# Will this change to a Trainium2 kernel pass its check?

The kernel runs 3 model parts in a row (pythia, gemma, granited) on the 8 cores of one Trainium2 chip. It is written with Tile and Bass and kept as a source tree under src/, which a build step joins into one file. The check builds it, runs it in the instruction-level simulator with the race detector on, and compares the outputs with a reference. The source before the change passes.

## The change

~~~diff
--- a/src/common/exchange.py
+++ b/src/common/exchange.py
@@ -12,6 +12,7 @@
     buffers: dict
     arrivals: int
     counted: bool = False
+    wait: bool = False
     @property
     def slots(self):
         return self.arrivals + (IN_FLIGHT if self.counted else 0)
@@ -21,9 +22,9 @@
         self.sent = []
         self.seen = []
         self.windows = 0
-    def open(self, name, buffers, slots, counted=False):
+    def open(self, name, buffers, slots, counted=False, wait=False):
         self.windows += 1
-        return Window(self, name, buffers, slots, counted)
+        return Window(self, name, buffers, slots, counted, wait)
     def settle(self, left=0):
         while len(self.sent) > left:
             self.wait_sent(0)
@@ -36,13 +37,20 @@
         window.cc.wait_inc(slot, n, acquire_for_writing=[source], block_collective=True)
         window.free_sent.append(slot)
 class Window:
-    def __init__(self, exchange, name, buffers, slots, counted):
+    def __init__(self, exchange, name, buffers, slots, counted, wait):
         self.exchange, self.counted = exchange, counted
         every = [b[:] for b in buffers]
         sems = RING if exchange.windows == 1 else slots
-        with exchange.tc.collective(replica_groups=GROUP, sems=sems, shared_outs=every, stream=name) as cc:
-            cc.wait_entry_barrier(synchronizes=every)
-        self.cc, self.free, self.free_sent = cc, list(cc.sems)[-slots:], []
+        self.block = exchange.tc.collective(replica_groups=GROUP, sems=sems, shared_outs=every, stream=name)
+        self.cc = self.block.__enter__()
+        self.free, self.free_sent = list(self.cc.sems)[-slots:], []
+        if wait:
+            self.cc.wait_entry_barrier(synchronizes=every)
+            self.close()
+    def close(self):
+        if self.block:
+            self.block.__exit__(None, None, None)
+            self.block = None
     def slot(self):
         return self.free.pop(0)
     def sent_slot(self):
@@ -59,6 +67,7 @@
         inc = self.cc.remote_dma_broadcast_einops(
             out, in_, remote_sem=recv, local_sem=sent, sizes=sizes or None, **{form: pattern}
         )
+        self.close()
         self.exchange.seen.append(self.cc.wait_inc(recv, inc, acquire=[out]).ins)
         if self.counted:
             n = self.exchange.nc.gpsimd.remote_dma_broadcast_local_sem_inc
--- a/src/common/program.py
+++ b/src/common/program.py
@@ -48,5 +48,5 @@
         for buffer, (area, shape) in spec.buffers.items():
             self.t[buffer] = self.shelf(area).tile(buffer, shape, BF16, align=DMA_ALIGN)
         tiles = [*(self.t[buffer] for buffer in spec.buffers), *others]
-        setattr(self, name, self.exchange.open(f"{self.owner}_{name}", tiles, spec.slots, spec.counted))
+        setattr(self, name, self.exchange.open(f"{self.owner}_{name}", tiles, spec.slots, spec.counted, spec.wait))
 
--- a/src/gemma/loads.py
+++ b/src/gemma/loads.py
@@ -66,7 +66,7 @@
     yield gains(L)
     for g, tiles in enumerate(GATE_UP):
         for n in range(len(tiles)):
-            yield gate_up(L, g, n, per=(1, 2, 4)[g], pace=(6, 3, 6)[g])
+            yield gate_up(L, g, n, per=(1, 2, 5)[g], pace=3 if (g, n) == (1, 0) else 6)
     for late in range(2):
         for n in range(CORES // 2):
             yield w_down(L, late, n)
--- a/src/gemma/plan.py
+++ b/src/gemma/plan.py
@@ -19,7 +19,8 @@
     "w_gu0a": area(0, 9, "p_outb", "r0c"),
     "w_gu0b": area(9, 9, "p_outb", "r0c"),
     "w_gu0c": area(18, 9, "p_outb", "r0c"),
-    "w_gu1": area(28.5, 27, "p_tail", "r0e"),
+    "w_gu1a": area(28.5, 13.5, "p_tail", "r0e"),
+    "w_gu1b": area(42, 13.5, "p_tail", "r0e"),
     "w_gu2a": area(127.5, 7.5, "p_tail", "r1d"),
     "w_gu2b": area(142.5, 4.5, "p_tail", "r1d"),
     "w_gu2c": area(135, 7.5, "g_attn", "r1d"),
@@ -71,7 +72,7 @@
     "short_beside": banks(3, 1, "g_d0", "r2e"),
 }
 GATE_UP = (
-    ((0, 6, "w_gu0a"), (6, 12, "w_gu0b"), (12, 18, "w_gu0c")), ((0, 18, "w_gu1"),),
+    ((0, 6, "w_gu0a"), (6, 12, "w_gu0b"), (12, 18, "w_gu0c")), ((0, 9, "w_gu1a"), (9, 18, "w_gu1b")),
     ((0, 5, "w_gu2a"), (5, 8, "w_gu2b"), (8, 13, "w_gu2c"), (13, 18, "w_gu2d")),
 )
 SCRATCH = {
@@ -85,7 +86,7 @@
     "pair": Spec({
         "kv_all": ("kv_all", [P, NCH, 2, 2, TC]),
         "x_rows": ("x_rows", [P, NCH, DS]),
-    }, arrivals=2 * NCH, counted=True),
+    }, arrivals=2 * NCH, counted=True, wait=True),
     "rows": Spec({
         "recv_o0": ("recv_o0", [P, CORES, DS]),
         "h2T0": ("h2T0", [P, 1, CORES, DS]),
--- a/src/gemma/stage_attention.py
+++ b/src/gemma/stage_attention.py
@@ -20,11 +20,11 @@
     "load": lambda L: L.loads.some(1),
 }
 STEPS = """
-load rows tq0 qe0 tx10 xe10 tx11 xe11 tx12 xe12 k1 rk0 v1 tk0 ke0 kve1 kvx1 s0 th0 qa1 mm0 ex0 xr0 xr1 xr2 pn0 tp0 pe0 q1 a0 me0
+load load load load rows tq0 qe0 tx10 xe10 tx11 xe11 tx12 xe12 k1 rk0 v1 tk0 ke0 kve1 kvx1 s0 th0 qa1 mm0 ex0 xr0 xr1 xr2 pn0 tp0 pe0 q1 a0 me0
 rs2 rp2 rq1 o00 od00 o01 oc01 o02 od02 o03 oc03 px00 o04 od04 o05 oc05 o06 od06 o07 oc07 px01 add_one_to_gains
 tx20 xe20 tx21 xe21 tx22 xe22 enter_j tx30 xe30 k2 tx31 xe31 v2 kve2 kvx2 sq3 tx32 xe32 xr3 enter_k rk1 tq1 qe1 qa2 tk1 ke1
-q2 rq2 k3 ap0 ya0 yg0 rs3 rp3 v3 kve3 kvx3 ts0 ra0 rb0 s1 th1 x10 yc0 tq2 qe2 qa3 mm1 ex1 tz0 rc0 rd0 q3 rq3 enter_o h0
-th20 he0 hx0 late rk2 tk2 ke2 pn1 tp1 pe1 tq3 qe3 s2 th2 a1 me1 mm2 ex2 o10 od10 o11 oc11 o12 od12 o13 oc13 px10 pn2 tp2 pe2
+q2 rq2 k3 ap0 ya0 yg0 rs3 rp3 v3 kve3 kvx3 ts0 ra0 rb0 s1 th1 x10 yc0 tq2 qe2 qa3 mm1 ex1 rk2 q3 tz0 rc0 rd0 tk2 ke2 pn1 tp1 pe1 h0
+th20 he0 hx0 rq3 enter_o late tq3 qe3 s2 th2 a1 me1 mm2 ex2 o10 od10 o11 oc11 o12 od12 o13 oc13 px10 pn2 tp2 pe2
 o14 od14 o15 oc15 a2 me2 o16 od16 o17 oc17 px11 rk3 tk3 ke3 o20 od20 o21 oc21 o22 od22 o23 oc23 px20
 o24 od24 o25 oc25 o26 od26 o27 oc27 px21 s3 th3 mm3 ex3 pn3
 enter_mid w0 load_third g0 tp3 pe3 u0 gm0 a3 me3 w1 g1 ap1 ya1 yg1 u1 gm1 ts1 ra1 rb1 x11 yc1 o30 od30 o31 oc31 tz1 rc1 rd1
@@ -34,8 +34,10 @@
 """
 LAST = ("ts ra rb x1 yc", "tz rc rd h", "th2 he hx")
 def last_norms(L, n):
-    for name in LAST[n].split():
+    for name in LAST[n].split() if n < 3 else ():
         TABLE[name](L, NCH - 1)
+    for c in range(NCH) if n == 3 else ():
+        L.exchange.settle_key(("x1t", c))
 def enter_j(L):
     for c in range(3):
         L.exchange.settle_key(("x_rows", c))
@@ -45,10 +47,10 @@
     L.arena.enter("g_k")
 def enter_o(L):
     L.arena.enter("g_o")
-    L.loads.until("gate_up23")
 def load_third(L):
-    section = L.loads.until("w_down00")
+    section = L.loads.until("gate_up23")
     L.stream.hold_section(section, L.h2_arrived, "leave the DMA engines to the exchanges of the first chunk")
+    L.loads.until("w_down00")
 def enter_mid(L):
     for c in range(NCH):
         L.exchange.settle_key(("kv", c))
--- a/src/granited/plan.py
+++ b/src/granited/plan.py
@@ -47,6 +47,6 @@
         yield name, (f"gathered{n}", shape)
 WINDOWS = {
     "gathers0": Spec(dict(gathered(0, "mix xm hid xa")), 11, counted=True),
-    "gathers1": Spec(dict(gathered(1, "last")), 4, counted=True),
+    "gathers1": Spec(dict(gathered(1, "last")), 4, counted=True, wait=True),
 }
 
--- a/src/granited/stage_decoder.py
+++ b/src/granited/stage_decoder.py
@@ -9,8 +9,8 @@
 from src.granited.residual import Residual, first_x
 LN_EXP, TANH = "natural_log_exp_and_others", "gelu_apprx_tanh_and_others"
 INPUT = (
-    "D00 Z0 D01 X00 g_d1 L2 D02 Z1 D03 X01 g_d2 L3 Z2 rope D04 D05 X02 g_d3 D06 D07 X03 P g_rows L4 keys0 keys1 keys2 keys3 "
-    "r0a L1 U00 S0 U01 G0 N0 F0 P r0s V00 V01 M0 U10 U11 G1 V10 V11 M1 U20 U21 G2 begin first Y0"
+    "D00 Z0 D01 X00 g_d1 L2 D02 Z1 D03 X01 g_d2 L3 Z2 rope D04 D05 X02 g_d3 Z3 D06 D07 X03 g_rows keys0 keys1 keys2 keys3 "
+    "r0a U00 S0 U01 G0 N0 F0 P r0s V00 V01 M0 U10 U11 G1 V10 V11 M1 U20 U21 G2 begin first loads_behind L5 Y0"
 )
 ORDERS = (
     "kv q score r0b open0 L3 soft V20 turn mix r0c L1 tanh V21 M2 U30 U31 G3 V30 input out "
--- a/src/pythia/stage_out.py
+++ b/src/pythia/stage_out.py
@@ -6,7 +6,7 @@
 from src.pythia.config import D, HW, MIX_TILES, NT
 from src.pythia.plan import REGIONS, SPLIT
 SCRIPT = (
-    "m0 s0 m1 s1 r0 g0 gain m2 s2 r1 g1 early m3 half s3 r2 g2 m4 load s4 r3 g3 m5 load s5 r4 g4 m6 s6 r5 g5 m7 s7 m8 s8 m9 s9 tail load load load r6 g6 "
+    "m0 s0 m1 s1 r0 g0 gain m2 s2 r1 g1 early m3 half s3 r2 g2 m4 load s4 r3 g3 m5 load s5 r4 g4 m6 s6 r5 g5 m7 s7 m8 s8 m9 s9 tail load r6 g6 "
     "tx00 tx01 xe00 xe01 sq0 tx02 xe02 rs0 rp0 k0 v0 kve0 kvx0 sq1 exp qa0 q0 sq2 r7 g7 rq0 rs1 rp1 r8 r9 g9"
 )
 def load_residual(L):
~~~

## Review

The change alters the exchange windows, the Gemma load schedule and the scripts of Granite and Pythia. What does the unchanged src/common/exchange.py do when a window opens, sends and waits?

~~~text
$ cat -n src/common/exchange.py | sed -n '1,80p'
1	from typing import NamedTuple
2	import concourse.bass as bass
3	from concourse.libnrt import PhysicalAddress, get_dma_mask_from_physical, logical_to_physical_core_id
4	from src.common.names import CORES, ENG, GROUP
5	from src.common.order import no_dep
6	GATHER = "R p f -> S p R f"
7	SCATTER = "R p S f -> S p R f"
8	RING = 64
9	IN_FLIGHT = 6
10	DMA_ENGINES = 16
11	class Spec(NamedTuple):
12	    buffers: dict
13	    arrivals: int
14	    counted: bool = False
15	    @property
16	    def slots(self):
17	        return self.arrivals + (IN_FLIGHT if self.counted else 0)
18	class Exchange:
19	    def __init__(self, tc):
20	        self.tc, self.nc = tc, tc.nc
21	        self.sent = []
22	        self.seen = []
23	        self.windows = 0
24	    def open(self, name, buffers, slots, counted=False):
25	        self.windows += 1
26	        return Window(self, name, buffers, slots, counted)
27	    def settle(self, left=0):
28	        while len(self.sent) > left:
29	            self.wait_sent(0)
30	    def settle_key(self, key):
31	        for i in reversed(range(len(self.sent))):
32	            if self.sent[i][4] == key:
33	                self.wait_sent(i)
34	    def wait_sent(self, i):
35	        window, slot, n, source, _ = self.sent.pop(i)
36	        window.cc.wait_inc(slot, n, acquire_for_writing=[source], block_collective=True)
37	        window.free_sent.append(slot)
38	class Window:
39	    def __init__(self, exchange, name, buffers, slots, counted):
40	        self.exchange, self.counted = exchange, counted
41	        every = [b[:] for b in buffers]
42	        sems = RING if exchange.windows == 1 else slots
43	        with exchange.tc.collective(replica_groups=GROUP, sems=sems, shared_outs=every, stream=name) as cc:
44	            cc.wait_entry_barrier(synchronizes=every)
45	        self.cc, self.free, self.free_sent = cc, list(cc.sems)[-slots:], []
46	    def slot(self):
47	        return self.free.pop(0)
48	    def sent_slot(self):
49	        if not self.counted:
50	            return None
51	        self.exchange.settle(IN_FLIGHT - 1)
52	        return self.free_sent.pop() if self.free_sent else self.slot()
53	    def gather(self, out, in_, pattern, key=None, **sizes):
54	        self._broadcast("repeat", out, in_, pattern, key, sizes)
55	    def scatter(self, out, in_, pattern, key=None, **sizes):
56	        self._broadcast("rearrange", out, in_, pattern, key, sizes)
57	    def _broadcast(self, form, out, in_, pattern, key, sizes):
58	        sent, recv = self.sent_slot(), self.slot()
59	        inc = self.cc.remote_dma_broadcast_einops(
60	            out, in_, remote_sem=recv, local_sem=sent, sizes=sizes or None, **{form: pattern}
61	        )
62	        self.exchange.seen.append(self.cc.wait_inc(recv, inc, acquire=[out]).ins)
63	        if self.counted:
64	            n = self.exchange.nc.gpsimd.remote_dma_broadcast_local_sem_inc
65	            self.exchange.sent.append((self, sent, n, in_, key))
66	        else:
67	            self.exchange.seen.append(self.cc.last_trigger.ins)
68	    def send(self, moves_of, engines, out, source, arrivals, key=None):
69	        sent, recv = self.sent_slot(), self.slot()
70	        ends = set()
71	        for arm in self.exchange.tc.SwitchCoreId([ENG.Pool], n=128):
72	            rank = arm.logical % CORES
73	            moves = moves_of(rank)
74	            self.cc.remote_dma_fused(transfers_to(arm, moves, recv.sem, engines), local_sem=sent)
75	            ends.add(len(moves) * engines)
76	            if arrivals(rank):
77	                self.cc.wait_inc(recv, arrivals(rank), acquire=[out])
78	        (end,) = ends
79	        self.exchange.sent.append((self, sent, end, source, key))
80	    def to_pair(self, halves, mine, key=None):
~~~

At line 43 the collective closes right after its entry barrier; sends follow outside the block. In the change, only _broadcast closes an unwaited window. Which lines of src open windows, send through them or settle their sources, and which of these paths lack a broadcast?

~~~text
$ grep -rnE '\.open\(|Spec\(|\.to_pair\(|\.send\(|settle|\.gather\(|\.scatter\(|\.cc\b|exchange\.seen|open_window|last_norms|def open' src
src/pythia/stage_out.py:32:    L.open_window("out_window", *L.y.tiles)
src/pythia/plan.py:47:WINDOWS = {"out_window": Spec({"got": ("got", [P, NT, D])}, Columns.arrivals(REGIONS), counted=True)}
src/schedule.py:50:    decoder.run(granited, gemma_down.Beside(gemma, gemma_attention.last_norms))
src/gemma/layer.py:30:        self.open_window("pair")
src/gemma/plan.py:85:    "pair": Spec({
src/gemma/plan.py:89:    "rows": Spec({
src/gemma/plan.py:93:    "late": Spec({
src/gemma/plan.py:97:    "end0": Spec({"recv0": ("recv0", [P, CORES, DS])}, 5, counted=True),
src/gemma/plan.py:98:    "end1": Spec({f"recv{c}": (f"recv{c}", [P, CORES, DS]) for c in range(1, NCH)}, 12, counted=True),
src/gemma/stage_attention.py:19:    "add_one_to_gains": add_one_to_gains, "xr": take_x_rows, "rows": lambda L: L.open_window("rows"), "late": lambda L: L.open_window("late"),
src/gemma/stage_attention.py:36:def last_norms(L, n):
src/gemma/stage_attention.py:41:        L.exchange.settle_key(("x_rows", c))
src/gemma/stage_attention.py:44:    L.exchange.settle_key(("x_rows", 3))
src/gemma/stage_attention.py:54:        L.exchange.settle_key(("kv", c))
src/gemma/stage_attention.py:63:        L.exchange.settle_key(("part_o", c))
src/gemma/stage_down.py:13:        L.exchange.settle_key(("part", L.pieces - PARTS))
src/gemma/stage_down.py:22:    L.layout.scatter(L.end1 if c else L.end0, L.t[f"recv{c}"][:, 2 * n : 2 * n + 2, :], part[:], ("part", number))
src/gemma/stage_down.py:48:        L.layout.gather(L.end0, rows_at(L, c), L.o_mine[:, c, :])
src/gemma/stage_down.py:52:def open_first(L):
src/gemma/stage_down.py:54:    L.open_window("end0", *L.y.tiles)
src/gemma/stage_down.py:57:def settle_parts(L):
src/gemma/stage_down.py:58:    L.exchange.settle()
src/gemma/stage_down.py:60:    def __init__(self, L, last_norms):
src/gemma/stage_down.py:61:        self.L, self.last_norms = L, last_norms
src/gemma/stage_down.py:69:            "F": step(finish), "Y": step(store), "P": step(settle_parts), "O": step(lambda L: L.open_window("end1")),
src/gemma/stage_down.py:70:            "W": step(lambda L, n: L.loads.some(n)), "Z": step(self.last_norms), **late_words(step),
src/gemma/qkv.py:36:    L.pair.to_pair(halves, L.kv_mine[:, c].rearrange("p m f -> p (m f)"), ("kv", c))
src/gemma/oproj.py:14:        L.exchange.settle_key(("part_o", c - 2))
src/gemma/oproj.py:23:    L.layout.scatter(L.late if c else L.rows, L.t[f"recv_o{c}"][:, blocks, :], L.part_o[c][:, blocks, :], ("part_o", c))
src/gemma/oproj.py:83:    L.exchange.settle_key(("x1t", c - 3))
src/gemma/oproj.py:91:    (L.late if c else L.rows).gather(out, L.x1t[c][:], GATHER, ("x1t", c))
src/common/rows.py:27:        window.scatter(out, parts, "R (S i) b f -> S (R i) b f", key)
src/common/rows.py:33:        window.gather(out, mine, "R (b i) f -> S (R i) b f", b=CORES)
src/common/rows.py:35:        window.send(lambda rank: [
src/common/columns.py:23:            "s": lambda k: self.chunks[k].scatter(),
src/common/columns.py:25:            "g": lambda k: self.chunks[k].region.gather(),
src/common/columns.py:36:        columns.window.gather(self.every.rearrange("p (r c) -> p r c", c=c), self.mine[:, 0:c], GATHER, self.mine_key)
src/common/columns.py:53:        columns.L.exchange.settle_key(("columns_part", self.n - 3))
src/common/columns.py:58:        self.region.columns.window.scatter(self.got, src, SCATTER, ("columns_part", self.n))
src/common/columns.py:70:            L.exchange.settle_key(("columns_mine", self.n % 3))
(71 lines in all)
~~~

The grep shows to_pair on pair, which waits, and a send in rows.py line 35. The behaviour of the library between entering a collective, its barrier and its exit decides the change of the windows. Where does lib define the entry barrier and the collective block?

~~~text
$ grep -rnE 'entry_barrier|def collective|class .*Collective' lib/concourse
(library or docs, not printed)
~~~

A grep in lib pointed to tile.py line 1200 for wait_entry_barrier and line 1416 for the single wait. What does the barrier wait order, and what changes if the first transfer carries it?

~~~text
$ cat -n lib/concourse/tile.py | sed -n '1180,1255p'
(library or docs, not printed)
~~~

The grep placed the method collective at tile.py line 2266. What does the block do at entry and exit, and does an open block restrict other instructions or other blocks?

~~~text
$ cat -n lib/concourse/tile.py | sed -n '2266,2345p'
(library or docs, not printed)
~~~

Line 2284 asserts that collectives are never nested; the docstring at lines 1200 to 1209 gives wait_entry_barrier to a core whose first operation in the basic block is not a transfer, since a transfer has the wait with it. Which addresses and lifetimes do the windows, halves of w_gu1 and neighbours have in Gemma?

~~~text
$ cat -n src/gemma/plan.py | sed -n '1,80p'
1	from src.common.arena import area, banks
2	from src.common.exchange import Spec
3	from src.common.names import CORES, P
4	from src.gemma.config import DS, NCH, TC
5	AREAS = {
6	    "w_k": area(97.5, 4.5, "p_out", "g_k"),
7	    "w_v": area(102, 4.5, "p_out", "g_k"),
8	    "w_q": area(106.5, 9, "p_out", "g_k"),
9	    "w_o": area(115.5, 9, "p_out", "g_mid"),
10	    "rotary": area(124.5, 2, "p_out", "g_mid"),
11	    "gain_row": area(152.5, 4.5, "p_out", "p_outb"),
12	    "gain_a": area(157, 4.5, "p_out", "g_k"),
13	    "kv_all": area(161.5, 4, "p_out", "g_mid"),
14	    "mask": area(165.5, 0.75, "p_out", "g_o"),
15	    "tables": area(166.25, 3.25, "p_out", "g_d2"),
16	    "x_rows": area(169.5, 2.25, "p_out", "g_d2"),
17	    "sums": area(171.75, 2.75, "p_out", "r2e"),
18	    "xT_first": area(188.5, 4.5, "p_out", "p_tail"),
19	    "w_gu0a": area(0, 9, "p_outb", "r0c"),
20	    "w_gu0b": area(9, 9, "p_outb", "r0c"),
21	    "w_gu0c": area(18, 9, "p_outb", "r0c"),
22	    "w_gu1": area(28.5, 27, "p_tail", "r0e"),
23	    "w_gu2a": area(127.5, 7.5, "p_tail", "r1d"),
24	    "w_gu2b": area(142.5, 4.5, "p_tail", "r1d"),
25	    "w_gu2c": area(135, 7.5, "g_attn", "r1d"),
26	    "w_gu2d": area(58, 7.5, "g_o", "r1d"),
27	    "kv_mine": area(55.5, 2, "p_tail", "g_o"),
28	    "q_work": area(152.5, 4, "p_tail", "g_o"),
29	    "junk": area(147.5, 5, "p_tail", "g_k"),
30	    "xT": area(57.5, 9, "g_attn", "g_k"),
31	    "h2T0": area(66.5, 4.5, "g_attn", "g_last"),
32	    "h2T": area(77.5, 13.5, "g_o", "r1d"),
33	    "qT": area(71, 2, "g_attn", "g_o"),
34	    "kT": area(73, 2, "g_attn", "g_o"),
35	    "a_work": area(174.5, 14, "g_attn", "g_d2"),
36	    "recv_o0": area(193, 4.5, "g_attn", "g_mid"),
37	    "recv_o1": area(95.5, 4.5, "g_o", "g_mid"),
38	    "recv_o2": area(100, 4.5, "g_o", "g_mid"),
39	    "recv_o3": area(91, 4.5, "g_o", "g_late"),
40	    "part_o0": area(188.5, 4.5, "g_attn", "g_late"),
41	    "part_o1": area(106.5, 4.5, "g_o", "g_late"),
42	    "small": area(198.5, 8.25, "g_attn", "r2e"),
43	    "act0": area(147.5, 1, "g_mid", "g_last"),
44	    "act1": area(148.5, 1.5, "g_rows", "r1d"),
45	    "hid0": area(55.5, 2.25, "g_mid", "g_d3"),
46	    "hid1": area(95.5, 6.75, "g_rows", "r2e"),
47	    "w_down00": area(150.5, 10.25, "g_mid", "g_d0"),
48	    "w_down01": area(116, 10.25, "g_late", "g_d1"),
49	    "w_down02": area(95.5, 10.25, "g_late", "g_d2"),
50	    "w_down03": area(105.75, 10.25, "g_last", "g_d3"),
51	    "w_down10": area(36.5, 10.25, "r1a", "r2e"),
52	    "w_down11": area(127.5, 10.25, "r1e", "r2e"),
53	    "w_down12": area(137.75, 10.25, "r1e", "r2e"),
54	    "w_down13": area(77.5, 10.25, "r1e", "r2e"),
55	    "recv0": area(188.5, 4.5, "g_last", "r0a"),
56	    "recv1": area(46.75, 4.5, "r1b", "r2e"),
57	    "recv2": area(51.25, 4.5, "r1b", "r2e"),
58	    "recv3": area(91, 4.5, "r1b", "r2e"),
59	    "part0": area(193, 4.5, "g_d0", "r0a"),
60	    "part1": area(58, 4.5, "r1e", "r2e"),
61	    "o_mine": area(174.5, 2.25, "g_rows", "r2e"),
62	    "work": area(176.75, 3.5, "g_rows", "r2e"),
63	    "rows1": area(161.5, 4.5, "r2a", "r2e"),
64	    "rows2": area(62.5, 4.5, "r2a", "r2e"),
65	    "rows3": area(16, 4.5, "r2a", "r2e"),
66	    "acc": banks(0, 4, "p_out", "g_last"),
67	    "turned": banks(4, 2, "p_out", "g_last"),
68	    "short": banks(6, 2, "p_out", "g_last"),
69	    "acc_beside": banks(0, 2, "g_d0", "r2e"),
70	    "turned_beside": banks(2, 1, "g_d0", "r2e"),
71	    "short_beside": banks(3, 1, "g_d0", "r2e"),
72	}
73	GATE_UP = (
74	    ((0, 6, "w_gu0a"), (6, 12, "w_gu0b"), (12, 18, "w_gu0c")), ((0, 18, "w_gu1"),),
75	    ((0, 5, "w_gu2a"), (5, 8, "w_gu2b"), (8, 13, "w_gu2c"), (13, 18, "w_gu2d")),
76	)
77	SCRATCH = {
78	    "junk": {"junk": 1}, "q_work": {"by_cos": 1, "by_sin": 1, "rotated": 4},
79	    "a_work": {
80	        "s": 2, "prob": 2, "probT": 2, "mix_mine": 2, "yg": 2, "junk_y": 1, "h2": 1, "h2_left": 1, "x1t": 3,
~~~

Which commands does the attention script run, and what stands between opening rows or late and its first broadcast?

~~~text
$ cat -n src/gemma/stage_attention.py | sed -n '1,80p'
1	from src.common.names import BF16, P
2	from src.common.order import run_script
3	from src.gemma import attention, oproj, qkv
4	from src.gemma import stage_up as up
5	from src.gemma.config import MJ, NCH, TC
6	from src.gemma.stage_down import open_first
7	from src.gemma.tables import add_one_to_gains, alloc_rows, take_x_rows
8	TABLE = {
9	    "sq": qkv.step_sq, "rs": qkv.step_rs, "rp": qkv.step_rp, "tx": qkv.step_tx, "xe": qkv.step_xe, "k": qkv.step_k,
10	    "v": qkv.step_v, "kve": qkv.step_kve, "kvx": qkv.step_kvx, "rk": qkv.step_rk, "qa": qkv.step_qa,
11	    "q": qkv.step_q, "rq": qkv.step_rq, "tk": qkv.step_tk, "tq": qkv.step_tq, "ke": qkv.step_ke, "qe": qkv.step_qe,
12	    "s": attention.step_s, "th": attention.step_th, "mm": attention.step_mm, "ex": attention.step_ex,
13	    "pn": attention.step_pn, "tp": attention.step_tp, "pe": attention.step_pe, "a": attention.step_a,
14	    "me": attention.step_me, "o": oproj.step_o, "od": oproj.step_od, "oc": oproj.step_oc, "px": oproj.step_px,
15	    "ap": oproj.step_ap, "ya": oproj.step_ya, "yg": oproj.step_yg, "ts": oproj.step_ts, "ra": oproj.step_ra,
16	    "rb": oproj.step_rb, "x1": oproj.step_x1, "yc": oproj.step_yc, "tz": oproj.step_tz, "rc": oproj.step_rc,
17	    "rd": oproj.step_rd, "h": oproj.step_h, "th2": oproj.step_th2, "he": oproj.step_he, "hx": oproj.step_hx,
18	    "w": up.step_w, "u": up.step_u, "g": up.step_g, "gm": up.step_gm,
19	    "add_one_to_gains": add_one_to_gains, "xr": take_x_rows, "rows": lambda L: L.open_window("rows"), "late": lambda L: L.open_window("late"),
20	    "load": lambda L: L.loads.some(1),
21	}
22	STEPS = """
23	load rows tq0 qe0 tx10 xe10 tx11 xe11 tx12 xe12 k1 rk0 v1 tk0 ke0 kve1 kvx1 s0 th0 qa1 mm0 ex0 xr0 xr1 xr2 pn0 tp0 pe0 q1 a0 me0
24	rs2 rp2 rq1 o00 od00 o01 oc01 o02 od02 o03 oc03 px00 o04 od04 o05 oc05 o06 od06 o07 oc07 px01 add_one_to_gains
25	tx20 xe20 tx21 xe21 tx22 xe22 enter_j tx30 xe30 k2 tx31 xe31 v2 kve2 kvx2 sq3 tx32 xe32 xr3 enter_k rk1 tq1 qe1 qa2 tk1 ke1
26	q2 rq2 k3 ap0 ya0 yg0 rs3 rp3 v3 kve3 kvx3 ts0 ra0 rb0 s1 th1 x10 yc0 tq2 qe2 qa3 mm1 ex1 tz0 rc0 rd0 q3 rq3 enter_o h0
27	th20 he0 hx0 late rk2 tk2 ke2 pn1 tp1 pe1 tq3 qe3 s2 th2 a1 me1 mm2 ex2 o10 od10 o11 oc11 o12 od12 o13 oc13 px10 pn2 tp2 pe2
28	o14 od14 o15 oc15 a2 me2 o16 od16 o17 oc17 px11 rk3 tk3 ke3 o20 od20 o21 oc21 o22 od22 o23 oc23 px20
29	o24 od24 o25 oc25 o26 od26 o27 oc27 px21 s3 th3 mm3 ex3 pn3
30	enter_mid w0 load_third g0 tp3 pe3 u0 gm0 a3 me3 w1 g1 ap1 ya1 yg1 u1 gm1 ts1 ra1 rb1 x11 yc1 o30 od30 o31 oc31 tz1 rc1 rd1
31	h1 o32 od32 o33 oc33 px30 th21 he1 hx1 o34 od34 o35 oc35 o36 od36 o37 oc37 px31 w2 g2 u2 gm2 w3 g3 ap2 ya2 yg2 enter_late
32	u3 gm3 ts2 ra2 rb2 x12 w4 g4 yc2 tz2 rc2 rd2 h2 u4 gm4 th22 he2 hx2 w5 g5 u5 gm5 early w6 g6 u6 gm6 w7 g7 u7 gm7
33	w8 g8 u8 gm8 ap3 enter_last ya3 yg3 open_end
34	"""
35	LAST = ("ts ra rb x1 yc", "tz rc rd h", "th2 he hx")
36	def last_norms(L, n):
37	    for name in LAST[n].split():
38	        TABLE[name](L, NCH - 1)
39	def enter_j(L):
40	    for c in range(3):
41	        L.exchange.settle_key(("x_rows", c))
42	    L.arena.enter("g_j")
43	def enter_k(L):
44	    L.exchange.settle_key(("x_rows", 3))
45	    L.arena.enter("g_k")
46	def enter_o(L):
47	    L.arena.enter("g_o")
48	    L.loads.until("gate_up23")
49	def load_third(L):
50	    section = L.loads.until("w_down00")
51	    L.stream.hold_section(section, L.h2_arrived, "leave the DMA engines to the exchanges of the first chunk")
52	def enter_mid(L):
53	    for c in range(NCH):
54	        L.exchange.settle_key(("kv", c))
55	    L.arena.enter("g_mid")
56	    L.hid = {0: L.place("hid0", [P, MJ, 1, TC], BF16)}
57	def enter_late(L):
58	    L.arena.enter("g_late")
59	    for key in ("w_down01", "w_down02"):
60	        L.loads.until(key)
61	def enter_last(L):
62	    for c in (2, 3):
63	        L.exchange.settle_key(("part_o", c))
64	    L.arena.enter("g_last")
65	    L.loads.until("w_down03")
66	TABLE.update({
67	    "warm": lambda L, n: L.consts.warm_up(L.acc([P, 512]), n), "enter_j": enter_j, "enter_k": enter_k, "enter_o": enter_o, "enter_mid": enter_mid, "load_third": load_third, "enter_late": enter_late,
68	    "enter_last": enter_last,
69	})
70	def first_steps(L, y0):
71	    L.x = y0
72	    step = lambda do: lambda *numbers: do(L, *numbers)
73	    steps = {name: step(TABLE[name]) for name in "tx xe sq rs rp k v kve kvx qa q rq".split()}
74	    return {**steps, "exp": lambda: L.nc.scalar.preload_act_table_set("exp_and_others")}
75	def run(L, others):
76	    alloc_rows(L)
77	    L.qT = L.place("qT", [P, 2, NCH, TC], BF16)
78	    L.kT = L.place("kT", [P, 2, NCH, TC], BF16)
79	    run_script(STEPS, {**TABLE, **others, "open_end": open_first}, L, nc=L.nc)
~~~

Window end0 and end1 open in stage_down.py at lines 54 and 69. Which step first broadcasts in each, and does another window open between them?

~~~text
$ cat -n src/gemma/stage_down.py | sed -n '1,80p'
1	from src.common.handover import Output
2	from src.common.names import ALU, BF16, CORES, F32, P
3	from src.common.norms import square_sum
4	from src.common.pe import accumulate, copy_in_turn
5	from src.gemma.config import DS, MJ, NCH, TC
6	from src.gemma.oproj import power, row_mean, row_sum
7	from src.gemma.stage_up import late_words
8	PARTS = 4
9	def project_down(L, c, b):
10	    nc = L.nc
11	    if b % 2 == 0:
12	        L.pieces += 1
13	        L.exchange.settle_key(("part", L.pieces - PARTS))
14	        L.part[c, b // 2] = L.pieces, L.place(f"part{min(c, 1)}", [P, 2, DS], BF16, bufs=PARTS)
15	    ps = L.acc([P, DS])
16	    columns = slice(b % 2 * DS, (b % 2 + 1) * DS)
17	    late, n = min(c, 1), max(c - 1, 0)
18	    accumulate(nc, ps[:], [(L.hid[late][:, k, n, :], L.w_down[late, b // 2][:, k, columns]) for k in range(MJ)])
19	    copy_in_turn(nc, b)(L.part[c, b // 2][1][:, b % 2, :], ps[:])
20	def exchange_piece(L, c, n):
21	    number, part = L.part[c, n]
22	    L.layout.scatter(L.end1 if c else L.end0, L.t[f"recv{c}"][:, 2 * n : 2 * n + 2, :], part[:], ("part", number))
23	def sum_rows(L, c):
24	    nc = L.nc
25	    L.ps_y2[c] = L.short([P, DS])
26	    L.layout.add_parts(L.ps_y2[c], L.t[f"recv{c}"])
27	    if c == 0:
28	        L.o_mine = L.place("o_mine", [P, NCH, DS], BF16)
29	    L.st_mine[2, c] = L.shelf("work").tile("ss2", [P, 1], F32, bufs=2)
30	    squares = L.shelf("work").tile("squares", [P, DS], BF16, bufs=2)
31	    square_sum(nc, squares[:], L.ps_y2[c][:], L.st_mine[2, c][:])
32	    L.y2[c] = L.shelf("work").tile("y2", [P, DS], F32, bufs=2)
33	    nc.vector.tensor_tensor(L.y2[c][:], L.ps_y2[c][:], L.gains[:, 2, :], ALU.mult)
34	def row_norm(L, c):
35	    total = row_sum(L, L.st_mine[2, c])
36	    r3 = L.shelf("work").tile("r3", [P, 1], F32, bufs=2)
37	    row_mean(L, r3, total)
38	    power(L, r3)
39	    L.nc.vector.scalar_tensor_tensor(
40	        L.o_mine[:, c, :], L.y2[c][:], r3[:], L.x1[:, c, :], ALU.mult, ALU.add
41	    )
42	def rows_at(L, c):
43	    return L.t[f"rows{c}"] if c else L.y.tiles[0]
44	def finish(L, c):
45	    if c:
46	        L.layout.send_to_root(L.end_rows, rows_at(L, c)[:], L.o_mine[:, c, :])
47	    else:
48	        L.layout.gather(L.end0, rows_at(L, c), L.o_mine[:, c, :])
49	def store(L, c):
50	    tile = rows_at(L, c)
51	    Output(L, [tile]).store(slice(c * TC, (c + 1) * TC), tile[:].rearrange("t b f -> t (b f)"))
52	def open_first(L):
53	    L.y = Output.place(L, ["y1"], [P, CORES, DS])
54	    L.open_window("end0", *L.y.tiles)
55	def begin(L):
56	    L.beside, L.pieces = "_beside", 0
57	def settle_parts(L):
58	    L.exchange.settle()
59	class Beside:
60	    def __init__(self, L, last_norms):
61	        self.L, self.last_norms = L, last_norms
62	    @property
63	    def y(self):
64	        return self.L.y
65	    def words(self):
66	        step = lambda do: lambda *numbers: do(self.L, *numbers)
67	        return {
68	            "D": step(project_down), "X": step(exchange_piece), "S": step(sum_rows), "N": step(row_norm),
69	            "F": step(finish), "Y": step(store), "P": step(settle_parts), "O": step(lambda L: L.open_window("end1")),
70	            "W": step(lambda L, n: L.loads.some(n)), "Z": step(self.last_norms), **late_words(step),
71	        }
72	    def place(self):
73	        return [self.L.tile(f"rows{c}", [P, CORES, DS], BF16, f"rows{c}") for c in range(1, NCH)]
74	    def use(self, window):
75	        self.L.end_rows = window
~~~

Granite changes its input script and marks only gathers1 as waiting. Where does the decoder open gathers0 and gathers1, and what do L4, L5, Z3, P and loads_behind do?

~~~text
$ cat -n src/granited/stage_decoder.py | sed -n '1,80p'
1	from src.common.handover import Output
2	from src.common.names import BF16
3	from src.common.order import behind, run_script, see_all
4	from src.common.pe import copy_in_turn, transposes
5	from src.granited.attend import mix, scores, softmax, turn
6	from src.granited.config import B, LAYERS
7	from src.granited.mlp import down_proj, gate_up, gather_hid, out_proj
8	from src.granited.project import alloc_keys, prep_keys, project_kv, project_q
9	from src.granited.residual import Residual, first_x
10	LN_EXP, TANH = "natural_log_exp_and_others", "gelu_apprx_tanh_and_others"
11	INPUT = (
12	    "D00 Z0 D01 X00 g_d1 L2 D02 Z1 D03 X01 g_d2 L3 Z2 rope D04 D05 X02 g_d3 D06 D07 X03 P g_rows L4 keys0 keys1 keys2 keys3 "
13	    "r0a L1 U00 S0 U01 G0 N0 F0 P r0s V00 V01 M0 U10 U11 G1 V10 V11 M1 U20 U21 G2 begin first Y0"
14	)
15	ORDERS = (
16	    "kv q score r0b open0 L3 soft V20 turn mix r0c L1 tanh V21 M2 U30 U31 G3 V30 input out "
17	    "r0d L8 V31 M3 U40 U41 G4 V40 V41 M4 gate_up silu r0e L6 U50 U51 G5 V50 V51 M5 U60 U61 G6 down send ahead "
18	    "next0 next1 next2 next3 V60 V61 M6",
19	    "r1a L6 W1 kv q score r1b L2 O soft U70 turn mix r1c L2 tanh U71 G7 V70 V71 M7 out r1d L2 U80 U81 G8 V80 V81 M8 "
20	    "gate_up silu r1e W1 L4 D10 D11 X10 D20 D21 X20 D30 D31 X30 down send ahead next0 next1 next2 next3",
21	    "r2a open1 W1 L2 kv q score r2b W1 L3 soft D12 turn mix tanh D13 X11 D22 D23 X21 D32 D33 X31 r2c L2 out "
22	    "D14 D15 X12 D24 D25 X22 D34 D35 X32 r2d gate_up silu D16 D17 X13 D26 D27 X23 D36 D37 X33 S1 N1 F1 "
23	    "r2e down last S2 N2 F2 S3 N3 F3 stores_behind Y1 Y2 Y3",
24	)
25	def begin(L, y):
26	    L.nc.scalar.preload_act_table_set(LN_EXP)
27	    L.tables.take_x(y)
28	    L.residual = Residual(L)
29	def wait_behind(L, engine, inst):
30	    behind(L.tc, engine.nop().ins, inst.ins, "leave the DMA engines to the gather")
31	def open_window(L, n, before):
32	    L.open_window(f"gathers{n}", *(before.place() if n else ()))
33	    if n:
34	        before.use(L.gathers1)
35	def out(L, l):
36	    L.x = L.residual.send("xm", out_proj(L, l))[:]
37	def send(L, l):
38	    L.x = L.residual.send("xa", L.y)[:]
39	def ahead(L):
40	    alloc_keys(L)
41	    L.nc.scalar.preload_act_table_set(LN_EXP)
42	def run(L, before):
43	    for l, order in enumerate((INPUT + " " + ORDERS[0], *ORDERS[1:])):
44	        names = [f"r{l}{part}" for part in "abcde"] + "g_d1 g_d2 g_d3 g_rows r0s".split()
45	        stages = {name: (lambda stage: lambda: L.arena.enter(stage))(name) for name in names}
46	        run_script(order, {
47	            **stages, **before.words(), "L": lambda n: L.w.some(n),
48	            "loads_behind": lambda: wait_behind(L, L.nc.sync, L.arrived),
49	            "exchange_behind": lambda: wait_behind(L, L.nc.gpsimd, L.arrived),
50	            "stores_behind": lambda: wait_behind(L, L.nc.sync, L.nc.gpsimd.nop()),
51	            "begin": lambda: begin(L, before.y), "open": lambda n: open_window(L, n, before),
52	            "w": lambda *digits: L.consts.warm_up(L.bank("warming"), int("".join(map(str, digits)))),
53	            "keys": lambda n: (n or alloc_keys(L), prep_keys(L, l, n)), "next": lambda n: prep_keys(L, l + 1, n),
54	            "rope": lambda: L.tables.rope(L.psum()), "first": lambda: first_x(L),
55	            "kv": lambda: project_kv(L, l), "q": lambda: project_q(L, l), "score": lambda: scores(L, l),
56	            "soft": lambda: softmax(L, l), "turn": lambda: turn(L, l), "mix": lambda: mix(L, l),
57	            "tanh": lambda: L.nc.scalar.preload_act_table_set(TANH), "input": lambda: L.residual.load(L.tables.x_own),
58	            "out": lambda: out(L, l), "gate_up": lambda: gate_up(L, l), "silu": lambda: gather_hid(L, l),
59	            "ahead": lambda: ahead(L), "down": lambda: down_proj(L, l), "send": lambda: send(L, l),
60	            "last": lambda: last(L, L.residual.last(L.y)),
61	        }, nc=L.nc)
62	    see_all(L.tc, L.nc.sync, [*L.stream.seen, *L.exchange.seen])
63	    y = Output(L, [L.t["last"]])
64	    y.store(slice(None), y.tiles[0][:].rearrange("b r n -> b (r n)"), by_all=True, queue=L.nc.scalar)
65	    L.exchange.settle()
66	def last(L, res):
67	    nc = L.nc
68	    o = L.small("osb", [B, 128, 2], BF16)
69	    for t in range(2):
70	        ps = L.ring("products", [B, 128], BF16)
71	        transposes(nc, [(ps[:], res[:, 32 * t : 32 * t + 32])], L.ident[:])
72	        copy_in_turn(nc, t + 1)(o[:, :, t], ps[:])
73	    L.gather("last", o[:].rearrange("b q t -> b (q t)"), "o")
~~~

rows first broadcasts at px00, late at px10, end0 at X00 and end1 at X10, with no printed opening between. The hazards to close are the nesting with out_window, the load stages and the removed P. Granite loses L4 and L1 before r0s and gains L5 after it, behind first and loads_behind. Which areas and stages bound its loads?

~~~text
$ cat -n src/granited/plan.py | sed -n '1,55p'
1	from src.common.arena import area, banks
2	from src.common.exchange import Spec
3	from src.common.names import CORES, P
4	from src.granited.config import B
5	AREAS = {
6	    "gathered0": area(166.25, 5, "r0b", "r2e"),
7	    "gathered1": area(102.5, 4, "r2a", "r2e"),
8	    "table32": area(76.25, 0.75, "g_mid", "r2e"),
9	    "consts": area(71, 5.25, "g_mid", "r2e"),
10	    "kt": area(180.25, 8.25, "g_d3", "r2a"),
11	    "small": area(188.5, 8.5, "r0s", "r2e"),
12	    "products": banks(4, 4, "g_d0", "r2e"),
13	    "keys": banks(4, 4, "g_d0", "r2e"),
14	    "warming": banks(0, 1, "r1a", "r2e"),
15	}
16	PAGES = {
17	    "g_d1": {0: "k0 150.5 k1 154.5"},
18	    "g_d2": {0: "kv 118.5 q0 122.5 q1 66.5"},
19	    "g_rows": {0: "v0 102.5 v1 106.5 o0 110.5 o1 114.5"},
20	    "r0a": {0: "gu0 150.5"},
21	    "r0b": {0: "gu1 118.5 d0 161.5 d1 66.5"},
22	    "r0c": {0: "gu2 102.5"},
23	    "r0d": {0: "gu3 0 d2 8 d3 12", 1: "k0 16 k1 20 kv 24 q0 110.5 q1 114.5"},
24	    "r0e": {1: "v0 150.5 v1 154.5 o0 118.5 o1 122.5 gu0 102.5 gu1 0"},
25	    "r1a": {1: "gu2 8 gu3 16 d0 161.5 d1 66.5 d2 28.5 d3 32.5"},
26	    "r1b": {2: "k0 110.5 k1 114.5"},
27	    "r1c": {2: "kv 150.5 q0 154.5"},
28	    "r1d": {2: "q1 118.5 v0 122.5"},
29	    "r1e": {2: "v1 24 o0 0 o1 4 gu0 8"},
30	    "r2a": {2: "gu1 110.5 gu2 28.5"},
31	    "r2b": {2: "gu3 150.5 d0 106.5 d1 118.5"},
32	    "r2c": {2: "d2 122.5 d3 24"},
33	}
34	LAST_USE = {"kv": "a", "q": "a", "v": "b", "o": "c", "gu": "d", "d": "e"}
35	def pages(stage):
36	    for l, words in PAGES[stage].items():
37	        words = words.split()
38	        yield from ((l, key, float(at)) for key, at in zip(words[::2], words[1::2]))
39	for stage in PAGES:
40	    for l, key, at in pages(stage):
41	        tag = key.rstrip("0123456789")
42	        last = (f"r{l - 1}e" if l else "g_rows") if tag == "k" else f"r{l}{LAST_USE[tag]}"
43	        AREAS[f"{key}_{l}"] = area(at, 8 if tag == "gu" else 4, stage, last)
44	def gathered(n, names):
45	    for name in names.split():
46	        shape = [B, CORES, 256] if name == "last" else [P, CORES, 4 * B if name == "hid" else 2 * B]
47	        yield name, (f"gathered{n}", shape)
48	WINDOWS = {
49	    "gathers0": Spec(dict(gathered(0, "mix xm hid xa")), 11, counted=True),
50	    "gathers1": Spec(dict(gathered(1, "last")), 4, counted=True),
51	}
~~~

In Gemma, the section held behind h2_arrived is now that of gate_up23, and four loads open attention. What surrounds the Pythia, Gemma and Granite scripts in schedule.py: stages, loads and windows?

~~~text
$ cat -n src/schedule.py | sed -n '1,60p'
1	from src.common.arena import area
2	from src.common.program import Layer
3	from src.gemma import stage_attention as gemma_attention
4	from src.gemma import stage_down as gemma_down
5	from src.gemma.layer import Gemma
6	from src.gemma.tables import spread_gain_a
7	from src.granited import stage_decoder as decoder
8	from src.granited.layer import Granited
9	from src.pythia import stage_attention as pythia_attention
10	from src.pythia import stage_norm as pythia_norm
11	from src.pythia import stage_out as pythia_out
12	from src.pythia.plan import WINDOWS
13	STAGES = "p_norm p_attn p_up p_out p_outb p_tail g_attn g_j g_k g_o g_mid g_late g_last g_d0 g_d1 g_d2 g_d3 g_rows".split()
14	STAGES += [f"r{l}{part}" for l in range(3) for part in "abcde"]
15	STAGES.insert(STAGES.index("r0b"), "r0s")
16	SHARED = {
17	    "consts": area(206.75, 1, "p_norm", "r2e"),
18	    "y1": area(161.5, 4.5, "g_last", "r0a"),
19	}
20	for i in range(4):
21	    SHARED[f"y0{i}"] = area(77.5 + 5 * i, 5, "p_out", "g_attn" if i < 3 else "g_j")
22	def half(program, gemma):
23	    program.arena.enter("p_outb")
24	    gemma.loads.until("gate_up00")
25	def tail(program, gemma):
26	    program.arena.enter("p_tail")
27	    gemma.place_tail()
28	def run(program):
29	    enter = program.arena.enter
30	    pythia, gemma, granited = Layer(program, "pythia", WINDOWS), Gemma(program), Granited(program)
31	    pythia_norm.run(pythia)
32	    enter("p_attn")
33	    pythia_attention.run(pythia)
34	    enter("p_up")
35	    pythia_attention.run_up(pythia)
36	    enter("p_out")
37	    pythia_out.load_residual(pythia)
38	    gemma.load_early()
39	    pythia_out.begin(pythia)
40	    pythia_out.run(pythia, {
41	        **gemma_attention.first_steps(gemma, pythia.y), "gain": lambda: spread_gain_a(gemma),
42	        "early": gemma.build_early, "half": lambda: half(program, gemma), "load": lambda: gemma.loads.some(1),
43	        "tail": lambda: tail(program, gemma),
44	    })
45	    enter("g_attn")
46	    gemma_attention.run(gemma, {"early": lambda L: granited.load_early()})
47	    enter("g_d0")
48	    gemma_down.begin(gemma)
49	    granited.build_early()
50	    decoder.run(granited, gemma_down.Beside(gemma, gemma_attention.last_norms))
~~~

gate_up10 stays at tail. Does first_x or the residual set arrived before loads_behind runs?

~~~text
$ cat -n src/granited/residual.py | sed -n '1,70p'
1	from src.common.arena import DMA_ALIGN
2	from src.common.names import ACTF, ALU, BF16, F32
3	from src.common.pe import accumulate, product
4	from src.granited.config import B
5	class Residual:
6	    def __init__(self, L):
7	        self.L = L
8	    def _add_half(self, out, y):
9	        self.L.nc.vector.scalar_tensor_tensor(out, y, 0.5, self.x[:], op0=ALU.mult, op1=ALU.add)
10	    def load(self, xs):
11	        L = self.L
12	        ps = L.psum()
13	        for t in range(2):
14	            product(L.nc, ps[:, 32 * t : 32 * t + 32], xs[:, t::2], L.ident[0:B, 0:B])
15	        self.x = L.small("resid", [128, 64], F32, bufs=2)
16	        L.nc.vector.tensor_copy(self.x[:], ps[:, 0:64])
17	    def send(self, name, y):
18	        L = self.L
19	        pay = L.source("pay", [128, 64], BF16, DMA_ALIGN)
20	        self._add_half(pay[:], y)
21	        got = L.gather_rows(name, pay[:], "pay")
22	        x = L.small("resid", [128, 64], F32, bufs=2)
23	        self._add_half(x[:], y)
24	        self.x = x
25	        return got
26	    def last(self, y):
27	        out = self.L.small("lastx", [128, 64], BF16)
28	        self._add_half(out[:], y)
29	        return out
30	def take(L, x, which, l):
31	    nc, xg, sq = L.nc, L.small("xg", [128, 16, B], BF16), L.small("sq", [128, 16, B], BF16)
32	    gain = L.tables.gains[:, which, l, :].unsqueeze(2).to_broadcast([128, 16, B])
33	    for half in (slice(0, 8), slice(8, 16)):
34	        nc.vector.tensor_tensor(xg[:, half], x[:, half], gain[:, half], op=ALU.mult)
35	    nc.scalar.activation(sq[:], x, ACTF.Square)
36	    L.xg, L.sq = xg, sq
37	def sum_squares(L):
38	    ss = L.psum()[:, 0:B]
39	    accumulate(L.nc, ss, [(L.consts.ones[:], L.sq[:, j]) for j in range(16)])
40	    return ss
41	def first_x(L):
42	    ps = L.psum()
43	    for j in range(16):
44	        product(L.nc, ps[:, B * j : B * j + B], L.tables.x_all[:, j::16], L.ident[0:B, 0:B])
45	        L.arrived = L.arrived if j else L.nc.tensor.nop()
46	    take(L, ps[:].rearrange("p (j b) -> p j b", b=B), 0, 0)
~~~

first_x sets arrived before loads_behind. The PSUM use of h0, q3 and rq3 was not shown. Does the changed kernel pass with those banks still open?

## Verdict

1. Windows without wait stay open until a broadcast. tile.py 2284 forbids nesting. Scripts broadcast out_window at s0 before early, rows at px00 before late, late at px10 before end0, end0 at X00 before open0, end1 at X10 before open1. pair and gathers1, used by send, wait at once.
2. pair and gathers1 still wait with synchronizes=every. In the other windows that wait is gone; a broadcast that is the collective's first operation in a basic block has the entry-barrier wait with it, and wait_inc still acquires each output.
3. Halves of w_gu1 occupy 28.5-42 and 42-55.5, the old bytes. Tail takes gate_up10; four attention loads take gate_up11, 20, 21 and 22, whose areas are live. gate_up23 is placed at g_mid, inside g_o to r1d.
4. Z3 settles x1t; part0 lives through r0a, and P precedes r0s.
5. Granite's v, o and gu0 pages are live at r0s; L5 takes the five loads formerly taken by L4 and L1. first_x sets arrived before loads_behind.
6. Still open: the PSUM rings between q3, h0 and rq3, and the step that sets h2_arrived, likely w0. These weigh most and are likely safe. Result: passes.

Forecast: passes.

## The check

~~~text
tile_stack_pythia_gemma_granited.py: 50 modules, 2517 lines
Relative error of output 0 in the simulator: 3.907e-03
Relative error of output 1 in the simulator: 6.517e-03
Relative error of output 2 in the simulator: 7.707e-03
1 passed
~~~

## What the pass rests on

The kernel passed; the result does not show which guard carries it. pair and rows overlap in the scripts, and pair waits at opening. Does any line of Gemma broadcast on pair, or does it carry sends alone?

~~~text
$ grep -rnE '\.pair\b|take_own|exchange\.windows|\.block\b|\.close\(|wait=True' src
src/gemma/tables.py:22:    L.x.own_rows(L.pair, L.x_rows[:, c, :], c, DS, ("x_rows", c))
src/gemma/plan.py:89:    }, arrivals=2 * NCH, counted=True, wait=True),
src/gemma/qkv.py:36:    L.pair.to_pair(halves, L.kv_mine[:, c].rearrange("p m f -> p (m f)"), ("kv", c))
src/common/handover.py:15:        window.take_own(out, x[:, 0 : CORES * width], CORES, lambda rank: [
src/common/exchange.py:43:        sems = RING if exchange.windows == 1 else slots
src/common/exchange.py:44:        self.block = exchange.tc.collective(replica_groups=GROUP, sems=sems, shared_outs=every, stream=name)
src/common/exchange.py:45:        self.cc = self.block.__enter__()
src/common/exchange.py:49:            self.close()
src/common/exchange.py:51:        if self.block:
src/common/exchange.py:52:            self.block.__exit__(None, None, None)
src/common/exchange.py:53:            self.block = None
src/common/exchange.py:70:        self.close()
src/common/exchange.py:93:    def take_own(self, out, source, parts, parts_of, key=None):
src/granited/plan.py:50:    "gathers1": Spec(dict(gathered(1, "last")), 4, counted=True, wait=True),
~~~

The grep answered: the lines printed for pair are take_own in handover.py line 15, reached from tables.py line 22, and to_pair in qkv.py line 36; both end in send, which does not call close. Does the build refuse the next opening without the wait in the specification of pair?

wait=True at src/gemma/plan.py line 89 makes pair wait for its entry barrier and close its collective at construction. Its printed uses, take_own and to_pair, end in Window.send, which never calls close(). Without the flag, pair is still the current collective when the word rows opens the next window at the start of the attention script. Tile allows one open collective, asserted at tile.py line 2284, so the build should stop in Window.__init__ at exchange.py line 45, before any core runs.

~~~diff
--- a/src/gemma/plan.py
+++ b/src/gemma/plan.py
@@ -86,7 +86,7 @@
     "pair": Spec({
         "kv_all": ("kv_all", [P, NCH, 2, 2, TC]),
         "x_rows": ("x_rows", [P, NCH, DS]),
-    }, arrivals=2 * NCH, counted=True, wait=True),
+    }, arrivals=2 * NCH, counted=True),
     "rows": Spec({
         "recv_o0": ("recv_o0", [P, CORES, DS]),
         "h2T0": ("h2T0", [P, 1, CORES, DS]),
~~~

It should be refused at the build: an AssertionError saying that tc.collective cannot be nested, raised while the window rows opens behind the still open pair. The simulator should not start.

~~~text
tile_stack_pythia_gemma_granited.py: 50 modules, 2517 lines
src/main.py:15: in tile_stack_pythia_gemma_granited_kernel
src/schedule.py:46: in schedule__run
src/gemma/stage_attention.py:81: in gemma_stage_attention__run
src/common/order.py:13: in common_order__run_script
src/gemma/stage_attention.py:19: in <lambda>
src/common/program.py:51: in open_window
src/common/exchange.py:27: in open
src/common/exchange.py:45: in __init__
E   AssertionError: tc.collective cannot be nested
1 failed
~~~

## Why

In the changed src/common/exchange.py a Window stays open until its first _broadcast calls close(), unless wait=True closes it at construction. The printed uses of pair are take_own and to_pair, and the grep shows no close() in either, so pair depends on the flag. The changed kernel passed. Without the flag on pair, the build stopped at exchange.py line 45, in the opening of rows, with "tc.collective cannot be nested". The runs do not isolate the moved loads, the halves of w_gu1, Z3, the flag of gathers1, or the missing barrier wait at the opening of the other windows. In these runs the kernel passed where pair's collective was closed before rows opened, and the build was refused where it was still open.

Read before the verdict: src/common/exchange.py:1-80, lib/concourse/tile.py:1180-1255, lib/concourse/tile.py:2266-2345, src/gemma/plan.py:1-80, src/gemma/stage_attention.py:1-80, src/gemma/stage_down.py:1-80, src/granited/stage_decoder.py:1-80, src/granited/plan.py:1-55, src/schedule.py:1-60, src/granited/residual.py:1-70.
